# Will this change to a Trainium2 kernel pass its check?

The kernel runs 3 model parts in a row (ditl, santa, persimmon) on the 8 cores of one Trainium2 chip. It is written with Tile and Bass and kept as a source tree under src/, which a build step joins into one file. The check builds it, runs it in the instruction-level simulator with the race detector on, and compares the outputs with a reference. The source before the change passes.

## The change

~~~diff
--- a/src/persimmon/layer.py
+++ b/src/persimmon/layer.py
@@ -34,17 +34,21 @@
 def score(env):
     placed = []
     def step(s, t):
+        if t == 1:
+            placed.append(turns.place(env, env.persimmon, s))
+        if t == 2:
+            placed.pop()()
+            scores.part(env, env.persimmon, s, 0)
+            scores.part(env, env.persimmon, s, 1)
+    return step
+def exponents(env):
+    def step(s, t):
         if t == 0:
-            placed.append(turns.place(env, env.persimmon, s))
-        if t == 1:
-            placed.pop()()
-        for j in ((), (0,), (1, 2))[t]:
-            scores.part(env, env.persimmon, s, j)
+            scores.part(env, env.persimmon, s, 2)
+            softmax.maxima(env, env.persimmon, s)
+        if t == 2:
+            softmax.exponents(env, env.persimmon, s)
     return step
-def maxima(env):
-    softmax.maxima(env, env.persimmon)
-def exponents(env):
-    return lambda s, t: softmax.exponents(env, env.persimmon, s) if t == 0 else None
 def weigh(env):
     softmax.spread(env, env.persimmon)
     def step(s, t):
--- a/src/persimmon/rotate.py
+++ b/src/persimmon/rotate.py
@@ -45,6 +45,8 @@
     nc.vector.wait_ge(s.pe.sem, k2)
     s.dve.up(nc.vector.tensor_copy(m.s9[:, :, 8], ps))
     s.free(s.pe, m.qd, m.newc, c.ident, c.pairs)
+    s.free(s.dve, m.qm, m.s9, *a.banks(0, 2))
+    s.free(s.act, m.qm, *a.banks(0))
     placed = (s.dve.n, s.act.n)
     return lambda: (nc.tensor.wait_ge(s.dve.sem, placed[0]), nc.tensor.wait_ge(s.act.sem, placed[1]))
 
--- a/src/persimmon/scores.py
+++ b/src/persimmon/scores.py
@@ -12,8 +12,6 @@
     n = s.dve.up(nc.vector.tensor_tensor(out=sel, in0=bank.rearrange("p (k n) -> p k n", n=8), in1=c.eight[:].unsqueeze(1).broadcast_to([128, 64, 8]), op=MUL))
     nc.vector.wait_ge(s.dve.sem, n)
     s.dve.up(nc.vector.tensor_reduce(out=m.s9[:, 8 * j : 8 * j + 8, 0:8], in_=sel.rearrange("p (g k) n -> p g k n", g=8), axis=AX, op=ADD))
-    if j == 2:
-        s.free(s.pe, m.qm)
-        s.free(s.dve, m.sel, m.s9, m.qm, c.eight, *a.banks(0, 2))
-        s.free(s.act, m.qm)
+    s.free(s.pe, m.qm)
+    s.free(s.dve, m.sel, m.s9, c.eight, a.psum[j])
 
--- a/src/persimmon/softmax.py
+++ b/src/persimmon/softmax.py
@@ -1,19 +1,18 @@
 from src.common.section import section
 from src.common.types import ACT, AX, MAX, MUL, SUB
 from src.persimmon import config as cfg
-def maxima(env, m):
+def maxima(env, m, s):
     nc = env.nc
     near, turned, best, back = (m.small[:, i, :] for i in range(4))
     dve = lambda s, inst: nc.vector.wait_ge(s.dve.sem, s.dve.up(inst))
-    with section(env, "c_softmax") as s:
-        s.dve.up(nc.vector.memset(near[:, 24:32], 0.0))
-        dve(s, nc.vector.tensor_reduce(out=near[:, 0:24], in_=m.s9[:], axis=AX, op=MAX))
-        dve(s, nc.vector.transpose(turned, near))
-        dve(s, nc.vector.tensor_reduce(out=best[:, 0:2], in_=turned.rearrange("p (n s) -> p n s", n=2), axis=AX, op=MAX))
-        dve(s, nc.vector.tensor_copy(turned.rearrange("p (n s) -> p n s", n=2), best[:, 0:2].unsqueeze(2).broadcast_to([128, 2, 16])))
-        dve(s, nc.vector.transpose(back, turned))
-        s.dve.up(nc.vector.tensor_tensor(out=m.e9[:], in0=m.s9[:], in1=back[:, 0:24].unsqueeze(2).broadcast_to([128, 24, 9]), op=SUB))
-        s.free(s.dve, m.s9, m.small, m.e9)
+    s.dve.up(nc.vector.memset(near[:, 24:32], 0.0))
+    dve(s, nc.vector.tensor_reduce(out=near[:, 0:24], in_=m.s9[:], axis=AX, op=MAX))
+    dve(s, nc.vector.transpose(turned, near))
+    dve(s, nc.vector.tensor_reduce(out=best[:, 0:2], in_=turned.rearrange("p (n s) -> p n s", n=2), axis=AX, op=MAX))
+    dve(s, nc.vector.tensor_copy(turned.rearrange("p (n s) -> p n s", n=2), best[:, 0:2].unsqueeze(2).broadcast_to([128, 2, 16])))
+    dve(s, nc.vector.transpose(back, turned))
+    s.dve.up(nc.vector.tensor_tensor(out=m.e9[:], in0=m.s9[:], in1=back[:, 0:24].unsqueeze(2).broadcast_to([128, 24, 9]), op=SUB))
+    s.free(s.dve, m.s9, m.small, m.e9)
 def exponents(env, m, s):
     s.act.up(env.nc.scalar.activation(m.p9[:], m.e9[:], ACT.Exp, scale=cfg.SCALE))
     s.free(s.act, m.p9, m.e9)
--- a/src/santa/layer.py
+++ b/src/santa/layer.py
@@ -138,7 +138,6 @@
     with tc.collective(replica_groups=ALL, shared_outs=landing, sems=8) as cc:
         down(env, cc, 0, 0, 2, 1, persimmon.score(env))
         persimmon.load_output(env)
-        persimmon.maxima(env)
         down(env, cc, 1, 0, 1, 2, persimmon.exponents(env))
         down(env, cc, 2, 0, 3, 3, persimmon.weigh(env))
         persimmon.weigh_rest(env)
~~~

## Review

The change moves score part 2 from the first of these down calls to the second, and maxima from a section of its own (c_softmax) into the second; the exponents stay in the second down call and go from t 0 to t 2. The old score step runs place at t 0, the returned wait and part 0 at t 1, and parts 1 and 2 at t 2. This read asks how many t steps each down section of src/santa/layer.py runs and what surrounds them.

~~~text
$ cat -n src/santa/layer.py | sed -n '80,158p'
80	        with section(env, "b_ln2c", 1) as s:
81	            two.turn(s, gains)
82	        exchange.gather(cc, 3, m.h2s0[:], m.h20[:], "R p k i -> S p R k i")
83	        ffn.up(env, m, 1, 3, env.b_up)
84	        env.stream.pause()
85	        out.add_bias(env, m, 0, 4)
86	def down(env, cc, slot, g, nb, i, between=None, then=None):
87	    m = env.santa
88	    part = ffn.down(env, m, g, nb, i, between)
89	    if then:
90	        then(env)
91	    exchange.scatter(cc, slot, getattr(m, f"z{nb}")[:], part[:], "R (S i) t f -> S (R i) t f", i=16)
92	    env.stream.sent(part)
93	def add_up(env, cc, slot, g, nbs, which, b, later=None, go=False, wait=True, before=()):
94	    waits = [*before, *nbs]
95	    for i, (nb, y) in enumerate(zip(nbs, ffn.add_up(env, env.santa, g, nbs, which, b, env.persimmon.work if g else None, go))):
96	        n = len(waits) if wait and i == len(nbs) - 1 else 0
97	        send = lambda cc, nb=nb, y=y, n=n: exchange.to_core_0(env, cc, slot, [env.y1[g][nb][r] for r in range(8)], y, [env.y1[g][k] for k in waits], n)
98	        send(cc) if later is None else later.append(send)
99	def store(env, g, nb):
100	    cols = slice(nb * 512, (nb + 1) * 512)
101	    with exchange.on_core_0(env):
102	        env.nc.sync.dma_start(out=env.outs[1][384 * g : 384 * g + 384, cols].rearrange("(r i) f -> r i f", i=48), in_=env.y1[g][nb])
103	def block_1(env):
104	    tc, m, stream = env.tc, env.santa, env.stream
105	    with tc.collective(replica_groups=ALL, shared_outs=[m.z0[:], m.z1[:], m.z2[:], m.z3[:]], sems=4) as cc:
106	        for i, nb in enumerate(out.ORDER):
107	            down(env, cc, i, 1, nb, i)
108	            ditl.store(env, i)
109	            if i:
110	                persimmon.load_projection(env, i - 1)
111	        ffn.up(env, m, 0, 0, env.b_up)
112	        stream.pause()
113	        ditl.store(env, 4)
114	        add_up(env, None, 1, 1, (0, 2), 1, 6, env.later)
115	def block_0(env):
116	    tc, m, c, stream = env.tc, env.santa, env.persimmon, env.stream
117	    with tc.collective(replica_groups=ALL, shared_outs=[c.hs[:], c.xr[:], env.y1[1][:, :, :, :], m.z0[:]], sems=5) as cc:
118	        ffn.up(env, m, 0, 1, env.b_up)
119	        stream.pause()
120	        ditl.store(env, 5)
121	        persimmon.load_values(env, (0,))
122	        add_up(env, None, 2, 1, (1, 3), 0, 7, env.later)
123	        ffn.up(env, m, 0, 2, env.b_up, persimmon.level(env))
124	        for send in env.later:
125	            send(cc)
126	        stream.pause()
127	        persimmon.norm(env)
128	        persimmon.share(env, cc, 0, 4)
129	        ffn.up(env, m, 0, 3, env.b_up)
130	        stream.pause()
131	        store(env, 1, 0)
132	        store(env, 1, 2)
133	        down(env, cc, 3, 0, 0, 0, persimmon.project(env), persimmon.rotate)
134	        store(env, 1, 1)
135	        store(env, 1, 3)
136	        persimmon.load_values(env, (1, 2))
137	    landing = [m.z1[:], m.z2[:], m.z3[:], c.mixes[:], c.ys[:], env.y1[0][:, :, :, :]]
138	    with tc.collective(replica_groups=ALL, shared_outs=landing, sems=8) as cc:
139	        down(env, cc, 0, 0, 2, 1, persimmon.score(env))
140	        persimmon.load_output(env)
141	        persimmon.maxima(env)
142	        down(env, cc, 1, 0, 1, 2, persimmon.exponents(env))
143	        down(env, cc, 2, 0, 3, 3, persimmon.weigh(env))
144	        persimmon.weigh_rest(env)
145	        persimmon.mix(env, cc, 3)
146	        add_up(env, cc, 4, 0, (0,), 0, 4, wait=False)
147	        add_up(env, cc, 4, 0, (2,), 1, 5, before=(0,))
148	        add_up(env, cc, 5, 0, (1,), 0, 4)
149	        add_up(env, cc, 6, 0, (3,), 1, 5, go=True)
150	        warm.up(env, 5, 3, 0)
151	        persimmon.output(env, cc, 7)
152	        store(env, 0, 0)
153	        store(env, 0, 2)
154	        stream.pause()
155	        store(env, 0, 1)
156	        store(env, 0, 3)
157	        stream.close()
158	        persimmon.finish(env)
~~~

This read asks which tiles turns.place in src/persimmon/rotate.py reads and writes, and what its section run frees.

~~~text
$ cat -n src/persimmon/rotate.py | sed -n '1,49p'
1	from src.common.section import section
2	from src.common.types import ADD, AX, BF16, MUL, POW
3	from src.persimmon import config as cfg
4	def run(env, m):
5	    nc, c, n = env.nc, env.consts, cfg.ROPE
6	    v, rot, t2 = m.qkv[:], m.rot[:], m.t2[:]
7	    coef = lambda t, w: t[:].unsqueeze(2).broadcast_to([48, 2, 4, w])
8	    dve, tt = lambda s, inst: nc.vector.wait_ge(s.dve.sem, s.dve.up(inst)), nc.vector.tensor_tensor
9	    ss, r, dot = m.ss[:, 0:8], m.ss[:, 8:16], m.ss[:, 16:20]
10	    by_head = lambda ap: ap.rearrange("p i h d -> p (i h) d")
11	    with section(env, "c_rotate") as s:
12	        dve(s, tt(out=t2, in0=v, in1=v, op=MUL))
13	        dve(s, nc.vector.tensor_reduce(out=ss, in_=by_head(t2), axis=AX, op=ADD))
14	        k = s.dve.up(nc.vector.tensor_scalar(out=ss, in0=ss, scalar1=1.0 / cfg.DH, scalar2=cfg.EPS, op0=MUL, op1=ADD))
15	        nc.gpsimd.wait_ge(s.dve.sem, k)
16	        s.pool.up(nc.gpsimd.tensor_tensor(out=r, in0=ss, in1=c.minus_half[0:48].broadcast_to([48, 8]), op=POW))
17	        s.dve.up(tt(out=rot, in0=v, in1=coef(m.cf, 64), op=MUL))
18	        s.dve.up(tt(out=t2[:, :, :, 0:n], in0=v[:, :, :, n : 2 * n], in1=coef(m.sf, 2 * n)[:, :, :, 0:n], op=MUL))
19	        dve(s, tt(out=t2[:, :, :, n : 2 * n], in0=v[:, :, :, 0:n], in1=coef(m.sf, 2 * n)[:, :, :, n : 2 * n], op=MUL))
20	        dve(s, tt(out=rot[:, :, :, 0 : 2 * n], in0=rot[:, :, :, 0 : 2 * n], in1=t2[:, :, :, 0 : 2 * n], op=ADD))
21	        nc.vector.wait_ge(s.pool.sem, s.pool.n)
22	        q4 = rot[:, 0].unsqueeze(2).broadcast_to([48, 4, 2, 64])
23	        s.dve.up(tt(out=m.qd[:], in0=q4, in1=r[:, 0:4].unsqueeze(2).unsqueeze(3).broadcast_to([48, 4, 2, 64]), op=MUL))
24	        dve(s, tt(out=t2[:, 0], in0=rot[:, 0], in1=rot[:, 1], op=MUL))
25	        dve(s, nc.vector.tensor_reduce(out=dot, in_=t2[:, 0], axis=AX, op=ADD))
26	        dve(s, tt(out=dot, in0=dot, in1=r[:, 0:4], op=MUL))
27	        dve(s, tt(out=dot, in0=dot, in1=r[:, 4:8], op=MUL))
28	        shape = [48, 2, 4, 16]
29	        wide = c.parity[:].unsqueeze(2).unsqueeze(3).broadcast_to(shape)
30	        s.dve.up(tt(out=m.newc[:], in0=dot.unsqueeze(1).unsqueeze(3).broadcast_to(shape), in1=wide, op=MUL))
31	        s.free(s.dve, m.qkv, m.rot, m.t2, m.ss, m.qd, m.newc, m.cf, m.sf, c.parity)
32	        s.free(s.pool, m.ss, c.minus_half)
33	def place(env, m, s):
34	    nc, c, a = env.nc, env.consts, env.arena
35	    t, ps = a.bank(0).bitcast(BF16)[:, 0:192].rearrange("p (h b) -> p h b", h=4), a.bank(2)[:, 0:24]
36	    for h in range(4):
37	        last = nc.tensor.transpose(t[:, h, :], m.qd[:, h].rearrange("p a d -> p (a d)"), c.ident[0:48, 0:48])
38	    k = s.pe.up(last)
39	    k2 = s.pe.up(nc.tensor.matmul(ps, m.newc[:].rearrange("p b h s -> p (b h s)"), c.pairs[:], start=True, stop=True))
40	    for i, (eng, up, copy) in enumerate(((nc.vector, s.dve, nc.vector.tensor_copy), (nc.scalar, s.act, nc.scalar.copy))):
41	        rows = slice(64 * i, 64 * i + 64)
42	        eng.wait_ge(s.pe.sem, k)
43	        out = m.qm[rows, :, i, :].rearrange("p g (b h) -> p g b h", b=2)
44	        up.up(copy(out, t[rows].rearrange("p h (g b) -> p g b h", b=2)))
45	    nc.vector.wait_ge(s.pe.sem, k2)
46	    s.dve.up(nc.vector.tensor_copy(m.s9[:, :, 8], ps))
47	    s.free(s.pe, m.qd, m.newc, c.ident, c.pairs)
48	    placed = (s.dve.n, s.act.n)
49	    return lambda: (nc.tensor.wait_ge(s.dve.sem, placed[0]), nc.tensor.wait_ge(s.act.sem, placed[1]))
~~~

The change shows scores.part called with j from 0 to 2. This read asks which banks, tiles and waits scores.part uses for each j.

~~~text
$ cat -n src/persimmon/scores.py | sed -n '1,18p'
1	from src.common.types import ADD, AX, MUL
2	def part(env, m, s, j):
3	    nc, c, a = env.nc, env.consts, env.arena
4	    kr, bank = env.stream.get(f"c_k{j}"), a.bank(j)
5	    for g in range(8):
6	        for k in range(4):
7	            at = (4 * g + k) * 16
8	            last = nc.tensor.matmul(bank[:, at : at + 16], kr[:, g, k * 128 : (k + 1) * 128], m.qm[:, 8 * j + g].rearrange("p k n -> p (k n)"), start=True, stop=True)
9	    nc.vector.wait_ge(s.pe.sem, s.pe.up(last))
10	    s.free(s.pe, kr)
11	    sel = m.sel[:, 64 * j : 64 * j + 64, :]
12	    n = s.dve.up(nc.vector.tensor_tensor(out=sel, in0=bank.rearrange("p (k n) -> p k n", n=8), in1=c.eight[:].unsqueeze(1).broadcast_to([128, 64, 8]), op=MUL))
13	    nc.vector.wait_ge(s.dve.sem, n)
14	    s.dve.up(nc.vector.tensor_reduce(out=m.s9[:, 8 * j : 8 * j + 8, 0:8], in_=sel.rearrange("p (g k) n -> p g k n", g=8), axis=AX, op=ADD))
15	    if j == 2:
16	        s.free(s.pe, m.qm)
17	        s.free(s.dve, m.sel, m.s9, m.qm, c.eight, *a.banks(0, 2))
18	        s.free(s.act, m.qm)
~~~

The step counts are not in santa/layer.py; down at lines 86 to 92 passes between to ffn.down. In scores.py line 14 the reduce into m.s9 has no wait after it, and the changed softmax reads m.s9 in the same section. This read asks where ffn.down calls the step and on which banks it works.

~~~text
$ cat -n src/santa/ffn.py | sed -n '1,80p'
1	from src.common.groups import Groups
2	from src.common.section import section
3	from src.common.types import ACT, ADD
4	from src.santa import config as cfg
5	FIRST, SECOND = [*range(0, 5), *range(8, 13)], [*range(5, 8), *range(13, 16)]
6	def moving(m, g, k):
7	    if not g:
8	        return m.h2s0[:, :, k, :]
9	    return m.h2s1a[:, :, FIRST.index(k), :] if k in FIRST else m.h2s1b[:, :, SECOND.index(k), :]
10	def tokens(m, g):
11	    return (m.h2s1a, m.h2s1b) if g else (m.h2s0,)
12	def up_first(env, m, bias):
13	    nc, a = env.nc, env.arena
14	    ws = [env.stream.get(f"b_up{j}") for j in range(4)]
15	    with section(env, "b_up1", 0) as s:
16	        for ks in (FIRST, SECOND):
17	            for n in range(4):
18	                for k in ks:
19	                    last = nc.tensor.matmul(a.bank(4 + n)[:, 0:384], ws[k // 4][:, k % 4, n * 128 : (n + 1) * 128], moving(m, 1, k), start=k == FIRST[0], stop=k == SECOND[-1])
20	                if ks is SECOND:
21	                    nc.scalar.wait_ge(s.pe.sem, s.pe.up(last))
22	                    s.act.up(gelu(env, m, s, 1, n, a.bank(4 + n), bias))
23	                    s.free(s.act, *a.banks(4 + n))
24	                    if n % 2:
25	                        s.free(s.act, getattr(m, f"hid1{n // 2}"))
26	        env.stream.go(nc.tensor)
27	        s.free(s.pe, m.h2s1a, m.h2s1b, *ws)
28	        s.free(s.act, m.cols)
29	def gelu(env, m, s, g, n, bank, bias):
30	    out = getattr(m, f"hid{g}{n // 2}")[:, n % 2, :].rearrange("p (t s i) -> p s t i", t=3, s=8)
31	    return env.nc.scalar.activation(out, bank[:, 0:384].rearrange("p (s t i) -> p s t i", s=8, t=3), ACT.Gelu_apprx_tanh, bias=m.cols[:, bias + n : bias + n + 1])
32	def up(env, m, g, part, bias, between=None):
33	    nc, a = env.nc, env.arena
34	    ws = [env.stream.get(f"b_up{j}") for j in range(4)]
35	    with section(env, f"b_up{g}{part}", part % 2) as s:
36	        groups = Groups(env, s, (4, 5))
37	        for n in (2 * part, 2 * part + 1):
38	            def matmuls(bank):
39	                for k in range(cfg.KT):
40	                    last = nc.tensor.matmul(bank[:, 0:384], ws[k // 4][:, k % 4, n * 128 : (n + 1) * 128], moving(m, g, k), start=k == 0, stop=k == cfg.KT - 1)
41	                return last
42	            groups.run(matmuls, (nc.scalar, s.act, lambda bank: [gelu(env, m, s, g, n, bank, bias)]))
43	            s.free(s.act, a.psum[4 + n % 2])
44	            if between and n % 2 == 0:
45	                between(s)
46	        if g == 0 and part == 3:
47	            nc.scalar.preload_act_table(ACT.Exp)
48	        env.stream.go(nc.tensor)
49	        s.free(s.pe, *tokens(m, g), *ws)
50	        s.free(s.act, getattr(m, f"hid{g}{part}"), m.cols)
51	def down(env, m, g, nb, i, between=None):
52	    nc, a, hids = env.nc, env.arena, [getattr(m, f"hid{g}{i}") for i in range(4)]
53	    part = getattr(m, f"part{g}{nb % (4, 3)[g]}")
54	    ws = [env.stream.get(f"b_down{j}") for j in range(4)]
55	    with section(env, f"b_down{g}{nb}", i % 2) as s:
56	        groups = Groups(env, s, (6, 7) if i % 2 == 0 else (7, 6))
57	        for t in range(3):
58	            def matmuls(bank):
59	                for k in range(cfg.HID):
60	                    last = nc.tensor.matmul(bank, hids[k // 2][:, k % 2, t * 128 : (t + 1) * 128], ws[k // 2][:, k % 2, nb * 512 : (nb + 1) * 512], start=k == 0, stop=k == cfg.HID - 1)
61	                return last
62	            groups.run(matmuls, (nc.scalar, s.act, lambda bank: [nc.scalar.copy(part[:, t, :], bank)]))
63	            if between:
64	                between(s, t)
65	            s.free(s.act, a.psum[groups.banks[t % 2]])
66	        env.stream.go(nc.tensor)
67	        s.free(s.pe, *hids, *ws)
68	        s.free(s.act, part)
69	    return part
70	def add_up(env, m, g, nbs, which, b, stats=None, go=False):
71	    nc, a, pair = env.nc, env.arena, nbs[0] % 2
72	    fold, ps, cols = env.consts.fold[:].rearrange("p t f -> p (t f)"), a.bank(b), slice(512 * pair, 512 * pair + 512)
73	    zs, y, x1 = [getattr(m, f"z{nb}") for nb in nbs], (m.ya, m.yb)[pair] if g else getattr(m, f"yo{nbs[0]}"), (m.x10, m.x11)[g]
74	    rows = slice(0, 128) if len(nbs) == 2 else slice(64 * (nbs[0] // 2), 64 * (nbs[0] // 2) + 64)
75	    with section(env, f"b_sum{g}{nbs[0]}", which) as s:
76	        if len(nbs) == 2:
77	            nc.tensor.matmul(ps, m.zeros[:], env.consts.blocks[0:1].rearrange("p b f -> p (b f)"), start=True, stop=False, skip_group_check=True)
78	        for t in range(3):
79	            f = fold[:, 48 * t : min(48 * t + 64, 144)]
80	            for nb, z in zip(nbs, zs):
~~~

Hazards to check: the m.s9 read after part 2's reduce, and the m.qm and bank reuse across sections. This read asks how src/common/section.py opens and closes a section and what up and free do.

~~~text
$ cat -n src/common/section.py | sed -n '1,26p'
1	from contextlib import contextmanager
2	ENGINES = ("pe", "act", "dve", "pool", "sp")
3	class Count:
4	    def __init__(self, sem):
5	        self.sem, self.n = sem, 0
6	    def up(self, inst, by=1):
7	        inst.then_inc(self.sem, by)
8	        self.n += by
9	        return self.n
10	class Section:
11	    def __init__(self, sems, done):
12	        self.done = done
13	        for name, sem in zip(ENGINES, sems):
14	            setattr(self, name, Count(sem))
15	    def free(self, count, *tensors, at=None):
16	        self.done.setdefault((count.sem, count.n if at is None else at), []).extend(t[:] for t in tensors)
17	@contextmanager
18	def section(env, name, which=0):
19	    done = {}
20	    s = Section(env.sems[which], done)
21	    with env.tc.tile_critical(name=name, done=done):
22	        yield s
23	        for e in ENGINES:
24	            c = getattr(s, e)
25	            if c.n:
26	                done.setdefault((c.sem, c.n), [])
~~~

ffn.down calls between with t 0 to 2, after the matmuls and copy of group t (lines 57 to 64). section.py showed a Count without any implicit wait (lines 6 to 9). This read asks what softmax.py does now.

~~~text
$ cat -n src/persimmon/softmax.py | sed -n '1,28p'
1	from src.common.section import section
2	from src.common.types import ACT, AX, MAX, MUL, SUB
3	from src.persimmon import config as cfg
4	def maxima(env, m):
5	    nc = env.nc
6	    near, turned, best, back = (m.small[:, i, :] for i in range(4))
7	    dve = lambda s, inst: nc.vector.wait_ge(s.dve.sem, s.dve.up(inst))
8	    with section(env, "c_softmax") as s:
9	        s.dve.up(nc.vector.memset(near[:, 24:32], 0.0))
10	        dve(s, nc.vector.tensor_reduce(out=near[:, 0:24], in_=m.s9[:], axis=AX, op=MAX))
11	        dve(s, nc.vector.transpose(turned, near))
12	        dve(s, nc.vector.tensor_reduce(out=best[:, 0:2], in_=turned.rearrange("p (n s) -> p n s", n=2), axis=AX, op=MAX))
13	        dve(s, nc.vector.tensor_copy(turned.rearrange("p (n s) -> p n s", n=2), best[:, 0:2].unsqueeze(2).broadcast_to([128, 2, 16])))
14	        dve(s, nc.vector.transpose(back, turned))
15	        s.dve.up(nc.vector.tensor_tensor(out=m.e9[:], in0=m.s9[:], in1=back[:, 0:24].unsqueeze(2).broadcast_to([128, 24, 9]), op=SUB))
16	        s.free(s.dve, m.s9, m.small, m.e9)
17	def exponents(env, m, s):
18	    s.act.up(env.nc.scalar.activation(m.p9[:], m.e9[:], ACT.Exp, scale=cfg.SCALE))
19	    s.free(s.act, m.p9, m.e9)
20	def spread(env, m):
21	    nc, c = env.nc, env.consts
22	    with section(env, "c_spread") as s:
23	        wide = m.p9[:, :, 0:8].unsqueeze(3).broadcast_to([128, 24, 8, 8])
24	        for half in range(2):
25	            g = slice(12 * half, 12 * half + 12)
26	            s.dve.up(nc.vector.tensor_tensor(out=m.px[:, g, 0:8, :], in0=wide[:, g], in1=c.eight[:].unsqueeze(1).unsqueeze(1).broadcast_to([128, 12, 8, 8]), op=MUL))
27	        s.dve.up(nc.vector.tensor_tensor(out=m.px[:, :, 8, :], in0=m.p9[:, :, 8:9].broadcast_to([128, 24, 8]), in1=c.first8[:].unsqueeze(1).broadcast_to([128, 24, 8]), op=MUL))
28	        s.free(s.dve, m.p9, m.px, c.eight, c.first8)
~~~

For m.e9 the reader is scalar.activation at softmax.py line 18 and the writer vector.tensor_tensor at line 15. The shown lines hold no wait of ACT on the dve counter between them. This read asks how Groups orders the matmuls of a group against the copies and what counts it uses beside the steps.

~~~text
$ cat -n src/common/groups.py | sed -n '1,18p'
1	class Groups:
2	    def __init__(self, env, s, banks):
3	        self.env, self.s, self.banks, self.at = env, s, banks, 0
4	        self.freed = {b: None for b in banks}
5	    def run(self, matmuls, *outs):
6	        b = self.banks[self.at % len(self.banks)]
7	        self.at += 1
8	        for count, n in self.freed[b] or ():
9	            self.env.nc.tensor.wait_ge(count.sem, n)
10	        bank = self.env.arena.bank(b)
11	        n = self.s.pe.up(matmuls(bank))
12	        self.freed[b] = []
13	        for engine, count, f in outs:
14	            engine.wait_ge(self.s.pe.sem, n)
15	            for inst in f(bank):
16	                count.up(inst)
17	            self.freed[b].append((count, count.n))
18	        return bank
~~~

groups.py showed that ffn.down counts on the same pe and act counters as the steps. softmax.py showed no wait of its own before the m.s9 read at line 10, and the change removes the section that began ahead of it. Whether two DVE instructions in a row need a wait between them is open. This search asks which pages of docs/ speak of same-engine ordering and races.

~~~text
$ grep -rnE 'same engine|same-engine|race detect|in order|program order|pipelin' docs
(library or docs, not printed)
~~~

The search in docs/ pointed to trainium-docs/engines/02-vector-engine.md lines 313 to 354, on consecutive DVE instructions. This read asks what the page says of two of them with no wait between them.

~~~text
$ cat -n docs/trainium-docs/engines/02-vector-engine.md | sed -n '322,358p'
(library or docs, not printed)
~~~

By 02-vector-engine.md, a held Vector instruction does not begin until all Vector instructions before it are done; the page's model of holding compares start quadrants. This search asks which docs explain done and the entry of a tile_critical.

~~~text
$ grep -rnE 'tile_critical|done=' docs
(library or docs, not printed)
~~~

The search pointed to programming-models/02-tile.md lines 118 to 165. This read asks whether Tile adds any wait inside a section.

~~~text
$ cat -n docs/trainium-docs/programming-models/02-tile.md | sed -n '114,170p'
(library or docs, not printed)
~~~

02-tile.md says that Tile puts no waits among the instructions of a section's body, whose order against each other is left to the kernel; with done=, Tile does order a body instruction behind what was done before the section to the tensors that it uses. This search asks which ACT waits and variable-engine waits src/ holds.

~~~text
$ grep -rnE '(scalar|eng|engine)\.wait_ge' src
src/ditl/mod.py:61:            nc.scalar.wait_ge(s.pe.sem, n)
src/ditl/ln.py:16:            eng.wait_ge(s.pe.sem, n)
src/ditl/ln.py:29:    nc.scalar.wait_ge(s.pe.sem, b)
src/ditl/attention.py:47:        nc.scalar.wait_ge(s.pe.sem, s.pe.up(last))
src/ditl/ffn.py:19:            nc.scalar.wait_ge(s.pe.sem, s.pe.up(last))
src/ditl/qkv.py:20:        nc.scalar.wait_ge(s.dve.sem, ready)
src/ditl/qkv.py:54:            eng.wait_ge(s.pe.sem, n)
src/ditl/qkv.py:68:        nc.scalar.wait_ge(s.pe.sem, s.pe.up(last))
src/ditl/pipeline.py:55:                nc.scalar.wait_ge(s.pe.sem, s.pe.up(last))
src/common/groups.py:14:            engine.wait_ge(self.s.pe.sem, n)
src/santa/ln.py:15:            eng.wait_ge(s.pe.sem, n)
src/santa/attention.py:24:        nc.scalar.wait_ge(s.dve.sem, self.maxed[i])
src/santa/attention.py:25:        nc.scalar.wait_ge(s.pe.sem, self.turned[i - 3])
src/santa/attention.py:48:        nc.scalar.wait_ge(s.pe.sem, self.mixed[i])
src/santa/attention.py:49:        nc.scalar.wait_ge(s.dve.sem, self.out[i])
src/santa/ffn.py:21:                    nc.scalar.wait_ge(s.pe.sem, s.pe.up(last))
src/santa/qkv.py:24:    nc.scalar.wait_ge(s.pe.sem, s.pe.up(last))
src/santa/out.py:30:            eng.wait_ge(s.pe.sem, s.pe.up(last))
src/santa/out.py:51:    nc.scalar.wait_ge(s.dve.sem, n)
src/persimmon/proj.py:11:    nc.scalar.wait_ge(s.pe.sem, s.pe.up(last))
src/persimmon/values.py:50:        nc.scalar.wait_ge(s.pe.sem, s.pe.up(last))
src/persimmon/rotate.py:42:        eng.wait_ge(s.pe.sem, k)
~~~

Of the waits listed, those that the two steps reach name pe, not dve. The question for the check: does it report the m.e9 or m.s9 pair?

## Verdict

1. The change places the queries at t 1, scores parts 0 and 1 at t 2, and puts part 2, maxima and exponents into section b_down01.
2. Queries and banks: the placed closure (rotate.py line 49) still precedes parts 0 and 1 on the tensor engine. For part 2, the new frees of m.qm and banks 0 and 2 let Tile order the next section.
3. m.e9: formerly written in c_softmax and read in b_down01, so Tile ordered the pair at the section edge. Now vector.tensor_tensor (softmax.py line 15) and scalar.activation (line 18) share one body, where Tile adds no wait between the two. ACT's waits there come from groups.py line 14, on pe; Groups makes the tensor engine wait for act (line 9). The tensor engine's dve waits of rotate.py line 49 belong to the earlier section. Nothing orders the read: it should fire.
4. m.s9: part 2's reduce (scores.py line 14) is followed by memset and the max reduce (softmax.py lines 9 and 10) without a wait on its count. Formerly a section edge lay between. No wait or drain stands between the reduce and the read: second race.
5. Deadlock: no cycle seen; the waits follow issue order. The heaviest risk is step 3: data race.

Forecast: data race.

## The check

~~~text
tile_stack_ditl_santa_persimmon.py: 50 modules, 2042 lines
E   concourse.bass_interp.WorkerRaceCondition: Worker process crashed during simulation: 1 (exit code 1), 2 (exit code 1), 3 (exit code 1), 4 (exit code 1), 5 (exit code 1), 6 (exit code 1), 7 (exit code 1), 8 (exit code 1)
E   Worker 1 raised bass_rust.RaceCondition: Single-core race (core 0)
E   READ(timed_kernel/c_s9_2147) without proper synchronization with prior op WRITE(timed_kernel/c_s9_2147) which is DVE instruction #318, but this READ is only synchronized with DVE instructions through #317.
E   Prior Instruction I-5471 : DVE TensorReduce wait:S[dve0]>=158 out=[dt.float32@timed_kernel/c_s9_2147_set+144:[[216, 128], [9, 8], [1, 8]]] in=[dt.float32@timed_kernel/c_sel_2134_set+1024:[[1536, 128], [8, 64], [1, 8]]] op=AluOpType.add axis=AxisListType.X  update:S[dve0]++1 layer=timed_kernel
E   Current Instruction I-5473 : DVE TensorReduce out=[dt.float32@timed_kernel/c_small_2150_set:[[128, 128], [1, 24]]] in=[dt.float32@timed_kernel/c_s9_2147_set:[[216, 128], [9, 24], [1, 9]]] op=AluOpType.max axis=AxisListType.X  update:S[dve0]++1 layer=timed_kernel
E   Prior WRITE AP: PhysicalAccessPattern(ap=[[216, 128], [9, 8], [1, 8]], offset=144, dtype=dt.float32, dynamic_ap_info=None, memref='timed_kernel/c_s9_2147', memsetref='timed_kernel/c_s9_2147_set', shape_register=None, bass_ap=None)
E   Current READ AP: PhysicalAccessPattern(ap=[[216, 128], [9, 24], [1, 9]], offset=0, dtype=dt.float32, dynamic_ap_info=None, memref='timed_kernel/c_s9_2147', memsetref='timed_kernel/c_s9_2147_set', shape_register=None, bass_ap=None)
E   Shadow view of prior WRITE:2747
E   Shadow view of current READ:2749
E   Prior Instruction Traceback:
E     File "test_sim_stack_ditl_santa_persimmon.py", line 1161, in test_tile_stack_ditl_santa_persimmon
E       _rtest()
E     File "test_sim_stack_ditl_santa_persimmon.py", line 867, in test_tile_stack_ditl_santa_persimmon
E       _ret = tile_stack_ditl_santa_persimmon_kernel(tc, ins, outs)
E     File "src/main.py:24, in tile_stack_ditl_santa_persimmon_kernel
E       schedule__run(env)
E     File "src/schedule.py:10, in schedule__run
E       santa_layer__block_0(env)
E     File "src/santa/layer.py:141, in santa_layer__block_0
E       santa_layer__down(env, cc, 1, 0, 1, 2, persimmon_layer__exponents(env))
E     File "src/santa/layer.py:88, in santa_layer__down
E       part = santa_ffn__down(env, m, g, nb, i, between)
E     File "src/santa/ffn.py:64, in santa_ffn__down
E       between(s, t)
E     File "src/persimmon/layer.py:47, in step
E       persimmon_scores__part(env, env.persimmon, s, 2)
E     File "src/persimmon/scores.py:14, in persimmon_scores__part
E       s.dve.up(nc.vector.tensor_reduce(out=m.s9[:, 8 * j : 8 * j + 8, 0:8], in_=sel.rearrange("p (g k) n -> p g k n", g=8), axis=common_types__AX, op=common_types__ADD))
E   Current Instruction Traceback:
E     File "test_sim_stack_ditl_santa_persimmon.py", line 1161, in test_tile_stack_ditl_santa_persimmon
E       _rtest()
E     File "test_sim_stack_ditl_santa_persimmon.py", line 867, in test_tile_stack_ditl_santa_persimmon
E       _ret = tile_stack_ditl_santa_persimmon_kernel(tc, ins, outs)
E     File "src/main.py:24, in tile_stack_ditl_santa_persimmon_kernel
E       schedule__run(env)
E     File "src/schedule.py:10, in schedule__run
E       santa_layer__block_0(env)
E     File "src/santa/layer.py:141, in santa_layer__block_0
E       santa_layer__down(env, cc, 1, 0, 1, 2, persimmon_layer__exponents(env))
E     File "src/santa/layer.py:88, in santa_layer__down
...
E     File "src/persimmon/softmax.py:9, in persimmon_softmax__maxima
E       dve(s, nc.vector.tensor_reduce(out=near[:, 0:24], in_=m.s9[:], axis=common_types__AX, op=common_types__MAX))
E   caused by RuntimeError: in instruction I-5473: OpDebugInfo(OpDebugInfoData { op_name: None, tensorizer_id: None, filename: Some("tile_stack_ditl_santa_persimmon.py"), lineno: Some(1209), bass_funcname: Some("persimmon_softmax__maxima"), kernel_name: Some("test_tile_stack_ditl_santa_persimmon:timed_kernel"), 
E   (The other workers' errors are in this exception's `raised`, and on stderr.)
1 failed
~~~

## Finding the cause

The check reported the m.s9 pair, and the printed lines did not reach the m.e9 pair, which lost its section edge in the same way. The question for this run: with a DVE wait ahead of the max reduce and an ACT wait ahead of the exponents, does the kernel pass?

The message names I-5473, the max reduce of softmax.py line 9, reading m.s9, and I-5471, part 2's reduce of scores.py line 14, DVE instruction 318; the read is ordered only through 317. The last wait before it (scores.py line 13) covers the product, not the reduce, and the kernel's lines put no wait at the memset between them. The change moved part 2 and maxima into one body, b_down01, dropping the c_softmax section, at whose edge Tile had ordered the pair. The same merging left m.e9 unordered: the vector subtraction in maxima writes it at t 0, and scalar.activation in exponents reads it at t 2, with ACT waiting there on pe counts. Two waits restore both orders: DVE waits for the memset's count, which follows the reduce's, and ACT waits for the current dve count.

~~~diff
--- a/src/persimmon/softmax.py
+++ b/src/persimmon/softmax.py
@@ -5,7 +5,7 @@
     nc = env.nc
     near, turned, best, back = (m.small[:, i, :] for i in range(4))
     dve = lambda s, inst: nc.vector.wait_ge(s.dve.sem, s.dve.up(inst))
-    s.dve.up(nc.vector.memset(near[:, 24:32], 0.0))
+    dve(s, nc.vector.memset(near[:, 24:32], 0.0))
     dve(s, nc.vector.tensor_reduce(out=near[:, 0:24], in_=m.s9[:], axis=AX, op=MAX))
     dve(s, nc.vector.transpose(turned, near))
     dve(s, nc.vector.tensor_reduce(out=best[:, 0:2], in_=turned.rearrange("p (n s) -> p n s", n=2), axis=AX, op=MAX))
@@ -14,6 +14,7 @@
     s.dve.up(nc.vector.tensor_tensor(out=m.e9[:], in0=m.s9[:], in1=back[:, 0:24].unsqueeze(2).broadcast_to([128, 24, 9]), op=SUB))
     s.free(s.dve, m.s9, m.small, m.e9)
 def exponents(env, m, s):
+    env.nc.scalar.wait_ge(s.dve.sem, s.dve.n)
     s.act.up(env.nc.scalar.activation(m.p9[:], m.e9[:], ACT.Exp, scale=cfg.SCALE))
     s.free(s.act, m.p9, m.e9)
 def spread(env, m):
~~~

The kernel likely passes: the max reduce is ordered behind part 2's reduce by the dve count, the exponents behind the subtraction, and both waits look back at instructions issued earlier, so no cycle is expected. Other tiles keep their order at the section edges.

~~~text
tile_stack_ditl_santa_persimmon.py: 50 modules, 2043 lines
Relative error of output 0 in the simulator: 2.409e-03
Relative error of output 1 in the simulator: 4.862e-03
Relative error of output 2 in the simulator: 5.117e-03
1 passed
~~~

The fix was run again with one part left out at a time (lines of the changed kernel):
- src/persimmon/softmax.py:8: needed; without it: E   concourse.bass_interp.WorkerRaceCondition: Worker process crashed during simulation: 1 (exit code 1), 2 (exit code 1), 3 (exit code 1), 4 (exit code 1), 5 (exit code 1), 6 (exit code 1), 7 (exit c
- src/persimmon/softmax.py:17: needed; without it: E   concourse.bass_interp.WorkerRaceCondition: Worker process crashed during simulation: 1 (exit code 1), 2 (exit code 1), 3 (exit code 1), 4 (exit code 1), 5 (exit code 1), 6 (exit code 1), 7 (exit c

## Why

The change put part 2's reduce into m.s9 (src/persimmon/scores.py line 14) and the max reduce that reads m.s9 (src/persimmon/softmax.py line 9) into one section, b_down01; before, the c_softmax section began between them. A memset came between the two, with no wait on the dve count. The run ended in a RaceCondition: the read was synchronized with DVE instructions through #317, and the write was #318. The DVE write of m.e9 also joined its ACT read there, with no ACT wait on dve. The fix added a wait for each pair and passed; leaving out either brought a WorkerRaceCondition whose printed lines name no tile. In these runs, both pairs held with a section edge or a dve wait between write and read, and a race was reported when either wait was missing inside the merged section.

Read before the verdict: src/santa/layer.py:80-158, src/persimmon/rotate.py:1-49, src/persimmon/scores.py:1-18, src/santa/ffn.py:1-80, src/common/section.py:1-26, src/persimmon/softmax.py:1-28, src/common/groups.py:1-18, docs/trainium-docs/engines/02-vector-engine.md:322-358, docs/trainium-docs/programming-models/02-tile.md:114-170.
